# Will this change to a Trainium2 kernel pass its check?

The kernel runs 3 model parts in a row (tinystar, lstm, stablelm) on the 8 cores of one Trainium2 chip. It is written with Tile and Bass and kept as a source tree under src/, which a build step joins into one file. The check builds it, runs it in the instruction-level simulator with the race detector on, and compares the outputs with a reference. The source before the change passes.

## The change

~~~diff
--- a/src/duet.py
+++ b/src/duet.py
@@ -55,22 +55,22 @@
     def pieces(self):
         low, high = (0, 1), (2, 3)
         return (
-            (self.second_drive, self.pump(2), self.drive(1, low), self.turn(3)),
-            (self.drive(1, high), self.own_inputs, self.columns, self.pump(2), self.drive(2, low), self.turn(3)),
-            (self.product(0), self.first_rows, self.pump(2), self.drive(2, high), self.turned_rows(0), self.turn(2)),
-            (self.statistics, self.pump(2), self.drive(3, (0, 1, 2)), self.turn(2)),
-            (self.own_columns, self.pump(2), self.qkv(0), self.drive(3, (3,)), self.turn(2)),
-            (self.pump(2), self.qkv(1), self.product(1), self.rotate, self.turn(2)),
-            (self.queries, self.decode.prepare, self.pump(2), self.scores(0), self.turned_rows(1), self.scores(1), self.rows(0, 1),
+            (self.second_drive, self.pump(3), self.drive(1, low), self.turn(4)),
+            (self.drive(1, high), self.own_inputs, self.columns, self.pump(3), self.drive(2, low), self.turn(2)),
+            (self.product(0), self.first_rows, self.pump(2), self.drive(2, high), self.turned_rows(0), self.turn(4)),
+            (self.statistics, self.pump(3), self.drive(3, (0, 1, 2)), self.turn(2)),
+            (self.own_columns, self.pump(3), self.qkv(0), self.drive(3, (3,))),
+            (self.pump(3), self.qkv(1), self.product(1), self.rotate),
+            (self.queries, self.decode.prepare, self.scores(0), self.pump(3), self.turned_rows(1), self.scores(1), self.rows(0, 1),
              self.weigh(0), self.weigh(1)),
-            (self.pump(2), self.product(2), self.scores(2), self.spread(0), self.spread(1), self.scores(3), self.rows(2, 3), self.mixed(0),
-             self.weigh(2), self.weigh(3), self.mixed(1), self.turned_rows(2)),
+            (self.pump(4), self.scores(2), self.scores(3), self.rows(2, 3), self.spread(0), self.spread(1), self.weigh(2), self.weigh(3),
+             self.qkv(2), self.mixed(0), self.mixed(1), self.spread(2), self.spread(3), self.product(2)),
         )
     def sends(self):
         ls, sl, gather = self.ls, self.sl, self.exchange.gather
         rows = lambda i: lambda: self.outputs.rows(self.exchange, ls, i)
         tokens, store = lambda: self.outputs.tokens(self.exchange, ls), self.outputs
-        return ((), (), (lambda: gather(sl.x[:], ls.first[:]),), (), (rows(0),), (), (rows(1), lambda: store.store_rows(0)), (rows(2), tokens))
+        return ((), (), (lambda: gather(sl.x[:], ls.first[:]),), (), (rows(0),), (), (rows(1), lambda: store.store_rows(0)), (tokens,))
     def run(self, outputs):
         self.outputs = outputs
         lanes, arena, c, ls, sl = self.lanes, self.arena, self.c, self.ls, self.sl
@@ -87,10 +87,11 @@
                 with Section(lanes, "centre") as s:
                     heads.turned(s, arena, c, sl)
         self.mix()
-        outputs.rows(self.exchange, ls, 3)
-        outputs.store_tokens()
         for half in range(2):
             self.exchange.gather(sl.mixall[half][:].rearrange("p r u b -> p r (u b)"), sl.mixt[half][:].rearrange("p u b -> p (u b)"))
+        for i in range(2, 4):
+            outputs.rows(self.exchange, ls, i)
+        outputs.store_tokens()
         for i in range(1, 4):
             outputs.store_rows(i)
         with Section(lanes, "warm") as s:
@@ -105,21 +106,18 @@
     def mix(self):
         d = self.decode
         with Section(self.lanes, "mix") as s:
-            self.stream.pump(s, len(self.stream.loads) - self.stream.sent)
             d.take(s, 0)
             d.take(s, 1)
-            self.product(3)(s)
             d.new_weights(s, 0)
-            d.spread(s, 2)
-            self.qkv(2)(s)
             d.finish(s, 0)
-            d.spread(s, 3)
             d.mix(s, 2)
             d.mix(s, 3)
-            self.turned_rows(3)(s)
             d.new_weights(s, 1)
             d.take(s, 2)
             d.take(s, 3)
             d.finish(s, 1)
+            self.turned_rows(2)(s)
+            self.product(3)(s)
+            self.turned_rows(3)(s)
             s.sp.wait(s.dve, s.dve.n)
 
--- a/src/lstm/cell.py
+++ b/src/lstm/cell.py
@@ -26,7 +26,7 @@
         for k in range(KT):
             last = nc.tensor.matmul(gate(arena, i, t, q), lhsT=p.w_back[:, k, q * P:(q + 1) * P], rhs=state[:, k, :],
                                     start=i + t == 0 and q in (IN, OUT) and k == 0, stop=k == KT - 1, skip_group_check=True)
-            if (q, k) in ((IN, 0), (CELL, KT - 1), (OUT, KT - 1)):
+            if q >= CELL and k == KT - 1:
                 counts.append(s.pe.mark(last))
     s.done(s.pe, p.w_back, arena.pairs[i % 2])
     s.give(p.w_back.name, s.pe)
--- a/src/lstm/project.py
+++ b/src/lstm/project.py
@@ -15,6 +15,7 @@
     for k in range(KT):
         last = nc.tensor.matmul(ps, lhsT=p.w_own[:, k, :], rhs=p.state[i][:, :, k, :], start=k == 0, stop=k == KT - 1)
     s.dve.wait(s.pe, s.pe.mark(last))
+    s.claim(s.dve, "yt read")
     by_core = lambda t: t.rearrange("p (r b) -> p r b", r=8)
     for t in range(2):
         out, x = p.yt[:, t, :].rearrange("p (b r) -> p r b", r=8), by_core(p.xown[:, 2 * i + t, :])
@@ -28,6 +29,7 @@
     ps = arena.bank16(bank)[0:SEQS, 0:2 * P]
     s.claim(s.pe, bank, "yt")
     n = moves.turn(s, c, ps, [p.yt[:, t, :] for t in range(2)])
+    s.give("yt read", s.pe, n)
     s.give(bank, s.act, moves.copy_after(s, s.act, p.y1[i][:].rearrange("p t u -> p (t u)"), ps, (s.pe, n)))
     s.done(s.pe, p.yt, c.ident, arena.pairs[bank // 2])
     s.hand(s.act, p.y1[i])
--- a/src/lstm/steps.py
+++ b/src/lstm/steps.py
@@ -11,20 +11,16 @@
             warm(s, arena, 4, c.ident[:], p.w_back[:, 0, :], 8)
             s.done(s.pe, c.ident)
             cell.drive(s, arena, c, p, 0, (0, 1, 2), (0,))
-            first = most = s.pe.n
+            most = s.pe.n
             cell.drive(s, arena, c, p, 0, (3,), (0,))
             ready = s.pe.n
             s.done(s.pe, state)
         else:
             state = p.state[(n - 1) // 2]
-            first, most, ready = cell.back(s, arena, p, i, t, state[:, (n - 1) % 2])
+            most, ready = cell.back(s, arena, p, i, t, state[:, (n - 1) % 2])
             s.hand(s.pe, state)
         cell.advance(s, arena, p, i, t, most, ready)
-        if n:
-            s.early(s.sp, p.send[1 - t])
-            s.done(s.pe, p.send[1 - t])
-        else:
-            s.sp.wait(s.pe, first)
+        s.sp.wait(s.dve, s.dve.n)
         for piece in pieces:
             piece(s)
     exchange.gather(p.state[i][:, t], p.send[t][:])
--- a/src/schedule.py
+++ b/src/schedule.py
@@ -33,7 +33,7 @@
         for load in loads:
             load.over(slots[slot])
     return [*first, *second[:3], w_back, w_in, h0a, h0b, b_in, w_own, *second[3:], c0, b_row, *keys[:12], *w_q, *w_k, *keys[12:],
-            *values[:10], *w_v, *values[10:], *w_o]
+            *values[:8], *w_v, *values[8:], *w_o]
 def run(tc, ins, outs):
     nc = tc.nc
     arena, lanes = Arena(nc), Lanes(tc, DMAS)
--- a/src/tinystar/layers.py
+++ b/src/tinystar/layers.py
@@ -14,5 +14,5 @@
         if l == 0:
             ffn.run(lanes, arena, c, p, l, stream, exchange, (1, 2, 1))
         else:
-            ffn.run(lanes, arena, c, p, l, stream, exchange, (2, 2, 0), y, tail, lambda s: keys.turn(s, 12))
+            ffn.run(lanes, arena, c, p, l, stream, exchange, (2, 2, 0), y, tail, lambda s: keys.turn(s, 14))
 
~~~

## Review

The change rearranges src/duet.py most heavily. How are the pieces and the sends of src/duet.py written before the change, and which helpers do they call?

~~~text
$ cat -n src/duet.py | sed -n '1,80p'
1	from src.common import norm
2	from src.common.order import Section
3	from src.common.types import Act
4	from src.common.warm import warm
5	from src.lstm import cell, project, start, steps
6	from src.stablelm import attend, heads, load, output
7	class Duet:
8	    def __init__(self, lanes, arena, c, ls, sl, keys, stream, exchange, ins, vectors):
9	        self.lanes, self.arena, self.c, self.ls, self.sl, self.stream, self.exchange = lanes, arena, c, ls, sl, stream, exchange
10	        self.keys, self.decode = keys, attend.Decode(lanes.nc, arena, c, sl)
11	        self.own, self.vectors, self.ins = lanes.dma(), vectors, ins
12	    def turn(self, n):
13	        return lambda s: self.keys.turn(s, n)
14	    def pump(self, n):
15	        return lambda s: self.stream.pump(s, n)
16	    def drive(self, i, quarters, step=(0, 1)):
17	        return lambda s: cell.drive(s, self.arena, self.c, self.ls, i, quarters, step)
18	    def second_drive(self, s):
19	        self.drive(0, range(4), (1,))(s)
20	    def columns(self, s):
21	        load.columns(s, self.arena, self.c, self.sl, 4)
22	    def warm(self, n):
23	        def piece(s):
24	            warm(s, self.arena, 5, self.c.ident[:], self.ls.w_back[:, 0, :], n)
25	            s.done(s.pe, self.c.ident)
26	        return piece
27	    def own_inputs(self, s):
28	        project.own_columns(s, self.c, self.ls, s.dve)
29	    def product(self, i):
30	        return lambda s: project.product(s, self.arena, self.c, self.ls, i, 7)
31	    def turned_rows(self, i):
32	        return lambda s: project.turned(s, self.arena, self.c, self.ls, i, 7)
33	    def first_rows(self, s):
34	        project.first_rows(s, self.arena, self.c, self.ls, 6)
35	    def statistics(self, s):
36	        heads.statistics(s, self.sl)
37	    def own_columns(self, s):
38	        load.own_input(s, self.c, self.sl, self.own)
39	    def qkv(self, part):
40	        return lambda s: heads.project(s, self.arena, self.c, self.sl, part)
41	    def rotate(self, s):
42	        heads.rotate(s, self.sl)
43	    def queries(self, s):
44	        heads.spread(s, self.arena, self.c, self.sl, self.decode)
45	    def scores(self, g):
46	        return lambda s: self.decode.scores(s, g)
47	    def rows(self, *groups):
48	        return lambda s: self.decode.rows(s, *groups)
49	    def weigh(self, g):
50	        return lambda s: self.decode.weigh(s, g)
51	    def spread(self, g):
52	        return lambda s: self.decode.spread(s, g)
53	    def mixed(self, g):
54	        return lambda s: self.decode.mix(s, g)
55	    def pieces(self):
56	        low, high = (0, 1), (2, 3)
57	        return (
58	            (self.second_drive, self.pump(2), self.drive(1, low), self.turn(3)),
59	            (self.drive(1, high), self.own_inputs, self.columns, self.pump(2), self.drive(2, low), self.turn(3)),
60	            (self.product(0), self.first_rows, self.pump(2), self.drive(2, high), self.turned_rows(0), self.turn(2)),
61	            (self.statistics, self.pump(2), self.drive(3, (0, 1, 2)), self.turn(2)),
62	            (self.own_columns, self.pump(2), self.qkv(0), self.drive(3, (3,)), self.turn(2)),
63	            (self.pump(2), self.qkv(1), self.product(1), self.rotate, self.turn(2)),
64	            (self.queries, self.decode.prepare, self.pump(2), self.scores(0), self.turned_rows(1), self.scores(1), self.rows(0, 1),
65	             self.weigh(0), self.weigh(1)),
66	            (self.pump(2), self.product(2), self.scores(2), self.spread(0), self.spread(1), self.scores(3), self.rows(2, 3), self.mixed(0),
67	             self.weigh(2), self.weigh(3), self.mixed(1), self.turned_rows(2)),
68	        )
69	    def sends(self):
70	        ls, sl, gather = self.ls, self.sl, self.exchange.gather
71	        rows = lambda i: lambda: self.outputs.rows(self.exchange, ls, i)
72	        tokens, store = lambda: self.outputs.tokens(self.exchange, ls), self.outputs
73	        return ((), (), (lambda: gather(sl.x[:], ls.first[:]),), (), (rows(0),), (), (rows(1), lambda: store.store_rows(0)), (rows(2), tokens))
74	    def run(self, outputs):
75	        self.outputs = outputs
76	        lanes, arena, c, ls, sl = self.lanes, self.arena, self.c, self.ls, self.sl
77	        start.send_inputs(ls, self.exchange)
78	        with Section(lanes, "start_state") as s:
79	            start.start_state(s, arena, c, ls)
80	            c.table(s, Act.Exp)
~~~

src/duet.py line 2 imports Section from src/common/order.py. Which waits do early, claim, give, hand and done place, and how do they turn into semaphore counts or tile dependencies?

~~~text
$ cat -n src/common/order.py | sed -n '1,76p'
1	class Lane:
2	    def __init__(self, engine, sem):
3	        self.engine, self.sem, self.n, self.seen = engine, sem, 0, {}
4	    def mark(self, inst, by=1):
5	        inst.then_inc(self.sem, by)
6	        self.n += by
7	        return self.n
8	    def wait(self, other, n):
9	        if n > self.seen.get(other, 0):
10	            self.engine.wait_ge(other.sem, n)
11	            self.seen[other] = n
12	    def wait_self(self):
13	        self.wait(self, self.n)
14	class Lanes:
15	    def __init__(self, tc, dmas):
16	        nc = tc.nc
17	        self.tc, self.nc = tc, nc
18	        self.spare = [tc.alloc_semaphore(f"dma{i}") for i in range(dmas)]
19	        self.pe = Lane(nc.tensor, tc.alloc_semaphore("lane_pe"))
20	        self.act = Lane(nc.scalar, tc.alloc_semaphore("lane_act"))
21	        self.dve = Lane(nc.vector, tc.alloc_semaphore("lane_dve"))
22	        self.pool = Lane(nc.gpsimd, tc.alloc_semaphore("lane_pool"))
23	        self.sp = Lane(nc.sync, None)
24	        self.dmas = []
25	    def dma(self):
26	        lane = Lane(None, self.spare.pop(0))
27	        self.dmas.append(lane)
28	        return lane
29	class Section:
30	    def __init__(self, lanes, name):
31	        self.lanes, self.name, self.keys, self.credits, self.arrivals = lanes, name, {}, {}, {}
32	        self.ends, self.hands, self.banks = {}, [], {}
33	        self.pe, self.act, self.dve, self.pool, self.sp = lanes.pe, lanes.act, lanes.dve, lanes.pool, lanes.sp
34	    def _all(self):
35	        return [self.pe, self.act, self.dve, self.pool, self.sp, *self.lanes.dmas]
36	    def __enter__(self):
37	        for lane in self._all():
38	            lane.n, lane.seen = 0, {}
39	        self.guard = self.lanes.tc.tile_critical(name=self.name, done=self.keys)
40	        self.guard.__enter__()
41	        return self
42	    def done(self, lane, *tensors):
43	        self.banks.update({(lane, t.name): (lane.n, t) for t in tensors if t.name.startswith("banks")})
44	        self.ends.setdefault(lane, {}).update((t.name, t) for t in tensors if not t.name.startswith("banks"))
45	    def hand(self, lane, *tensors, skip=0):
46	        self.hands.append((lane, lane.n + skip, tensors))
47	    def alone(self, c, lane, *tensors):
48	        self.hand(lane, *tensors)
49	        lane.mark(lane.engine.copy(c.spark[:], c.minus_half[:]) if lane is self.act else lane.engine.engine_nop())
50	    def early(self, lane, *tensors):
51	        lane.engine.clobber_nop([lane.engine.lower_ap(t[:]) for t in tensors])
52	    def give(self, what, lane, n=None):
53	        self.credits.setdefault(what, []).append((lane, lane.n if n is None else n))
54	    def claim(self, lane, *what):
55	        for one in what:
56	            for other, n in self.credits.pop(one, ()):
57	                lane.wait(other, n)
58	    def arrived(self, lane, tensor):
59	        for dma, n in self.arrivals.get(tensor.name, ()):
60	            lane.wait(dma, n)
61	    def load(self, lane, out, in_, *tensors, engine=None, run=None):
62	        cap = {"max_dma_last_dim": run} if run else {}
63	        n = lane.mark((engine or self.lanes.nc.sync).dma_start(out=out, in_=in_, **cap), 16)
64	        if tensors:
65	            self.done(lane, *tensors)
66	        return n
67	    def __exit__(self, *args):
68	        if args[0] is None:
69	            for (lane, _), (n, bank) in self.banks.items():
70	                self.keys.setdefault((lane.sem, n), []).append(bank[:])
71	            for lane, n, tensors in self.hands:
72	                self.keys.setdefault((lane.sem, min(n, lane.n)), []).extend(t[:] for t in tensors)
73	            for lane in self._all():
74	                if lane.n:
75	                    self.keys.setdefault((lane.sem, lane.n), []).extend(t[:] for t in self.ends.get(lane, {}).values())
76	        return self.guard.__exit__(*args)
~~~

In src/common/order.py lines 36 to 58 counts restart and credits live per Section, so a claim waits just for a give made earlier in that Section. The change claims "yt read" in product and gives it in turned. Which waits order p.yt and the banks in src/lstm/project.py?

~~~text
$ cat -n src/lstm/project.py | sed -n '1,41p'
1	import concourse.bass as bass
2	from src.common import moves
3	from src.common.types import P, Alu
4	from src.lstm.config import AHEAD, FT, KT, PER, SEQS
5	def own_columns(s, c, p, lane):
6	    for i, n in enumerate(AHEAD):
7	        src = p.xt[i][:].rearrange("p r (n f b) -> p n f r b", f=FT, b=PER)[:, :, bass.ds(c.pid % FT, 1)]
8	        out = p.xown[:, i:i + n, :].rearrange("p n (f r b) -> p n f r b", f=1, r=8)
9	        lane.mark((s.lanes.nc.scalar.copy if lane is s.act else s.lanes.nc.vector.tensor_copy)(out, src))
10	    s.done(lane, p.xown, *p.xt)
11	def product(s, arena, c, p, i, bank):
12	    nc = s.lanes.nc
13	    ps = arena.bank(bank)[:, 0:2 * SEQS]
14	    s.claim(s.pe, bank)
15	    for k in range(KT):
16	        last = nc.tensor.matmul(ps, lhsT=p.w_own[:, k, :], rhs=p.state[i][:, :, k, :], start=k == 0, stop=k == KT - 1)
17	    s.dve.wait(s.pe, s.pe.mark(last))
18	    by_core = lambda t: t.rearrange("p (r b) -> p r b", r=8)
19	    for t in range(2):
20	        out, x = p.yt[:, t, :].rearrange("p (b r) -> p r b", r=8), by_core(p.xown[:, 2 * i + t, :])
21	        last = nc.vector.scalar_tensor_tensor(out, by_core(ps[:, t * SEQS:(t + 1) * SEQS]), p.b_own[:, 0:1], x, Alu.add, Alu.add)
22	    n = s.dve.mark(last)
23	    s.give(bank, s.dve)
24	    s.give("yt", s.dve, n)
25	    s.done(s.pe, p.w_own, p.state[i], arena.pairs[bank // 2])
26	    s.done(s.dve, p.yt, p.b_own, p.xown, arena.pairs[bank // 2])
27	def turned(s, arena, c, p, i, bank):
28	    ps = arena.bank16(bank)[0:SEQS, 0:2 * P]
29	    s.claim(s.pe, bank, "yt")
30	    n = moves.turn(s, c, ps, [p.yt[:, t, :] for t in range(2)])
31	    s.give(bank, s.act, moves.copy_after(s, s.act, p.y1[i][:].rearrange("p t u -> p (t u)"), ps, (s.pe, n)))
32	    s.done(s.pe, p.yt, c.ident, arena.pairs[bank // 2])
33	    s.hand(s.act, p.y1[i])
34	    s.done(s.act, arena.pairs[bank // 2])
35	def first_rows(s, arena, c, p, bank):
36	    ps = arena.bank16(bank)[:, 0:P]
37	    s.claim(s.pe, bank, "yt")
38	    n = moves.turn(s, c, ps, [p.yt[:].rearrange("p t b -> p (t b)")[:, 0:P]])
39	    s.give(bank, s.dve, moves.copy_after(s, s.dve, p.first[:], ps, (s.pe, n)))
40	    s.done(s.pe, p.yt)
41	    s.hand(s.dve, p.first)
~~~

In src/lstm/project.py line 24 gives "yt" from dve and line 29 claims it on pe, so in one Section the transposing pass waits for the write; product(2) and turned(2) now fall in step7 and mix. Which banks and credits do scores, weigh and spread use in src/stablelm/attend.py?

~~~text
$ cat -n src/stablelm/attend.py | sed -n '1,80p'
1	from src.common import moves
2	from src.common.types import P, Act, Alu, Axis
3	from src.stablelm.config import CHUNK, E, HEADS, OWN, PARTS, PER, SCALE
4	from src.stablelm.heads import regroup
5	SCORES = MIX = (4, 5, 0, 1)
6	class Decode:
7	    def __init__(self, nc, arena, c, p):
8	        self.nc, self.arena, self.c, self.p = nc, arena, c, p
9	        self.counts = {}
10	    def note(self, s, lane, *key):
11	        self.counts.setdefault((s, *key), []).append((lane, lane.n))
12	    def follow(self, s, lane, *key):
13	        for other, n in self.counts.get((s, *key), ()):
14	            lane.wait(other, n)
15	    def prepare(self, s):
16	        for px in self.p.px:
17	            s.dve.mark(self.nc.vector.memset(px[:], 0.0))
18	        self.note(s, s.dve, "cleared")
19	        s.done(s.dve, *self.p.px)
20	    def scores(self, s, g):
21	        nc, p, bank = self.nc, self.p, SCORES[g]
22	        s.claim(s.pe, bank)
23	        ps = self.arena.bank(bank)[:, 0:P].rearrange("p (h b) -> p h b", b=PER)
24	        for keys in p.keys[PARTS * g:PARTS * (g + 1)]:
25	            s.claim(s.pe, ("turned", keys.name))
26	        self.follow(s, s.pe, "queries")
27	        for b in range(g * PER, (g + 1) * PER):
28	            keys = p.keys[b // CHUNK]
29	            for t in range(2):
30	                last = nc.tensor.matmul(ps[:, :, b % PER], lhsT=keys[:, b % CHUNK, :, t], rhs=p.qx[:, t, :, b], start=b % PER + t == 0,
31	                                        stop=b % PER + t == PER, skip_group_check=True)
32	        s.pe.mark(last)
33	        self.note(s, s.pe, "scored", g)
34	        for keys in p.keys[PARTS * g:PARTS * (g + 1)]:
35	            s.give(keys.name, s.pe)
36	        s.done(s.pe, p.qx, self.arena.pairs[bank // 2], *p.keys[PARTS * g:PARTS * (g + 1)])
37	    def turned_scores(self, g):
38	        return self.arena.bank(SCORES[g])[:, P:2 * P]
39	    def rows(self, s, *groups):
40	        p, counts = self.p, []
41	        for g in groups:
42	            self.follow(s, s.act, "scored", g)
43	            counts.append(moves.copy(s, s.act, p.scores[:, g, :], self.arena.bank(SCORES[g])[:, 0:P]))
44	            s.done(s.act, p.scores, self.arena.pairs[SCORES[g] // 2])
45	        for g, n in zip(groups, counts):
46	            s.pe.wait(s.act, n)
47	            s.pe.mark(self.nc.tensor.transpose(self.turned_scores(g), p.scores[:, g, :], self.c.ident32[:]))
48	            self.note(s, s.pe, "rows", g)
49	            s.done(s.pe, p.scores, self.arena.pairs[SCORES[g] // 2], self.c.ident32)
50	    def weigh(self, s, g):
51	        nc, p, pair = self.nc, self.p, self.arena.pairs[SCORES[g] // 2]
52	        col = lambda i: p.stat[:, i, g:g + 1]
53	        self.follow(s, s.dve, "rows", g)
54	        s.dve.mark(nc.vector.reduce_max(col(1), self.turned_scores(g), axis=Axis.X))
55	        s.dve.wait_self()
56	        n = s.dve.mark(nc.vector.tensor_scalar(col(1), col(1), col(0), -SCALE, Alu.max, Alu.mult))
57	        s.act.wait(s.dve, n)
58	        s.act.mark(nc.scalar.activation(p.weights[:, g, :], self.turned_scores(g), Act.Exp, bias=col(1), scale=SCALE, accum_out=col(3)))
59	        s.act.mark(nc.scalar.activation(col(2), col(0), Act.Exp, bias=col(1), scale=SCALE))
60	        s.give(SCORES[g], s.act)
61	        self.note(s, s.act, "weighed", g)
62	        s.done(s.dve, p.stat, pair)
63	        s.done(s.act, p.stat, p.weights, pair)
64	    def spread(self, s, g):
65	        nc, p = self.nc, self.p
66	        col = lambda i: p.stat[:, i, g:g + 1]
67	        self.follow(s, s.dve, "weighed", g)
68	        s.dve.mark(nc.vector.tensor_tensor(col(4), col(3), col(2), Alu.add))
69	        s.dve.wait_self()
70	        s.dve.mark(nc.vector.reciprocal(col(4), col(4)))
71	        s.dve.wait_self()
72	        s.dve.mark(nc.vector.tensor_scalar(p.weights[:, g, :], p.weights[:, g, :], col(4), None, Alu.mult))
73	        s.dve.mark(nc.vector.tensor_tensor(col(5), col(2), col(4), Alu.mult))
74	        s.dve.wait_self()
75	        s.dve.mark(nc.vector.transpose(p.back[:, g, :], p.weights[:, g, :]))
76	        s.dve.wait_self()
77	        src = p.back[:, g, :].rearrange("p (r s b) -> p r s b", r=2, s=2)
78	        out = p.px[g][:].rearrange("p r (h s) b -> p h r s b", s=2)
79	        s.act.wait(s.dve, s.dve.n)
80	        self.follow(s, s.act, "cleared")
~~~

In src/stablelm/attend.py scores claims banks 4, 5, 0, 1 and gives each keys.name on pe. The change drops the pump in mix. How does pump in src/common/stream.py claim memory and count loads?

~~~text
$ cat -n src/common/stream.py | sed -n '1,45p'
1	RING = 10
2	RUN, LONG = 512, 1536
3	def split(out, in_, n):
4	    return [(out[:, i:i + n], in_[:, i:i + n]) for i in range(0, out.shape[1], n)]
5	class Load:
6	    def __init__(self, tensor, *copies, run=None):
7	        self.tensor, self.copies, self.names, self.run = tensor, copies, [tensor.name], run
8	    def over(self, *tensors):
9	        self.names += [t.name for t in tensors]
10	        return self
11	class Slots:
12	    def __init__(self, tensors):
13	        self.tensors, self.put, self.got = tensors, 0, 0
14	    def free(self, s, *tensors):
15	        s.hand(s.pe, *tensors)
16	        for t in tensors:
17	            s.give(t.name, s.pe)
18	    def load(self, view, run=RUN):
19	        self.put += 1
20	        t = self.tensors[(self.put - 1) % len(self.tensors)]
21	        return Load(t, *split(t[:], view, 1 if run == RUN else 2), run=run)
22	    def halves(self, low, high, run=RUN):
23	        load, n = self.load(low), 1 if run == RUN else 2
24	        half = load.tensor.shape[0] // 2
25	        return Load(load.tensor, *split(load.tensor[0:half], low, n), *split(load.tensor[half:], high, n), run=run)
26	    def take(self):
27	        self.got += 1
28	        return self.tensors[(self.got - 1) % len(self.tensors)]
29	class Stream:
30	    def __init__(self, lanes):
31	        self.lanes = lanes
32	        self.rings = [lanes.dma() for i in range(RING)]
33	        self.loads, self.sent = [], 0
34	    def add(self, loads):
35	        self.loads += loads
36	    def pump(self, s, n=1):
37	        for load in self.loads[self.sent:self.sent + n]:
38	            lane = self.rings[self.sent % RING]
39	            s.sp.wait(lane, lane.n)
40	            s.claim(s.sp, *load.names)
41	            for out, in_ in load.copies:
42	                s.load(lane, out, in_, run=load.run)
43	            s.hand(lane, load.tensor)
44	            s.arrivals.setdefault(load.tensor.name, []).append((lane, lane.n))
45	            self.sent += 1
~~~

Pump counts change in the steps: src/duet.py lines 58 to 66 hold 2 per step and mix sent the rest. The load order in src/schedule.py changes at line 36. Which slot does each load take over?

~~~text
$ cat -n src/schedule.py | sed -n '1,52p'
1	from src.common.arena import Arena
2	from src.common.consts import Consts
3	from src.common.exchange import Exchange
4	from src.common.order import Lanes
5	from src.common.stream import RING, Stream, split
6	from src.duet import Duet
7	from src.outputs import Outputs
8	from src.lstm import load as lstm_load
9	from src.lstm import start as lstm_start
10	from src.lstm.config import STEPS
11	from src.lstm.plan import Plan as LstmPlan
12	from src.stablelm import load as stablelm_load
13	from src.stablelm.keys import Keys
14	from src.stablelm.plan import Plan as StablelmPlan
15	from src.tinystar import layers as tinystar
16	from src.tinystar import load as tinystar_load
17	from src.tinystar.plan import Plan as TinystarPlan
18	SENDS = 2 + 2 * 2 + 2 + STEPS + 1 + 1 + STEPS // 2 + 2 + 2
19	DMAS = RING + 4
20	def all_loads(ins, c, ts, ls, sl):
21	    first, second = tinystar_load.loads(ins, ts, 0), tinystar_load.loads(ins, ts, 1)
22	    keys = stablelm_load.cache(sl.raw, ins["stablelm_k_past"], lambda out, src: split(out, src, 4))
23	    values = stablelm_load.cache(sl.values, ins["stablelm_v_past"], lambda out, src: split(out, src, 4))
24	    w_q, w_k, w_v, w_o = stablelm_load.weights(ins, sl)
25	    slots = ts.slots.tensors
26	    for i, load in enumerate(values[12:]):
27	        load.over(sl.keys[i])
28	    for i, slot in ((0, 5), (2, 2), (4, 3), (6, 4)):
29	        for load in values[i:i + 2]:
30	            load.over(slots[slot])
31	    w_back, w_in, h0a, h0b, c0, b_row, b_in, w_own = lstm_load.loads(ins, c, ls)
32	    for slot, loads in ((0, w_q), (1, w_k), (6, (c0, *w_v))):
33	        for load in loads:
34	            load.over(slots[slot])
35	    return [*first, *second[:3], w_back, w_in, h0a, h0b, b_in, w_own, *second[3:], c0, b_row, *keys[:12], *w_q, *w_k, *keys[12:],
36	            *values[:10], *w_v, *values[10:], *w_o]
37	def run(tc, ins, outs):
38	    nc = tc.nc
39	    arena, lanes = Arena(nc), Lanes(tc, DMAS)
40	    ts, ls, sl = TinystarPlan(arena), LstmPlan(arena), StablelmPlan(arena)
41	    stream = Stream(lanes)
42	    def first(s, c):
43	        tinystar_load.first(s, ins, c, ts, lanes.dma())
44	    c = Consts(lanes, arena, first)
45	    outputs = Outputs(nc, outs, c.pid)
46	    stream.add(all_loads(ins, c, ts, ls, sl))
47	    keys, vectors = Keys(sl), lanes.dma()
48	    buffers = [*(t[:] for t in (*ts.kvall, *ts.htx, ts.partx, *ls.xt, *ls.state, sl.x, *sl.mixall, *sl.y2all)), *outputs.buffers()]
49	    with Exchange(tc, SENDS, buffers) as exchange:
50	        hand_over = lambda s, ready: lstm_start.turned(s, arena, c, ls, ready)
51	        tinystar.run(lanes, arena, c, ts, stream, exchange, ins, vectors, (ls.b_in, sl.bias), ls.y0, hand_over, keys)
52	        Duet(lanes, arena, c, ls, sl, keys, stream, exchange, ins, vectors).run(outputs)
~~~

In src/schedule.py lines 26 and 27 values[12:] take over sl.keys from index 0, and lines 35 and 36 fix the order of the loads; pump in src/common/stream.py claims names on sp inside one Section. How many copies and loads do cache and weights in src/stablelm/load.py return?

~~~text
$ cat -n src/stablelm/load.py | sed -n '1,42p'
1	import concourse.bass as bass
2	from src.common.stream import Load, split
3	from src.common.types import P, Alu
4	from src.stablelm.config import CHUNK, E, GROUPS, KT, OWN, PER
5	def small(s, ins, p, lane):
6	    act = s.lanes.nc.scalar
7	    for n, name in enumerate(("stablelm_g_a", "stablelm_b_a")):
8	        s.load(lane, p.rows[n * KT:(n + 1) * KT, :], ins[name].rearrange("(r p) -> r p", p=P), engine=act)
9	    for n, name in enumerate(("stablelm_b_q", "stablelm_b_k", "stablelm_b_v")):
10	        s.load(lane, p.bias[0:1, n * OWN:(n + 1) * OWN], ins[name].rearrange("(o n) -> o n", o=1), engine=act)
11	    for n, name in enumerate(("stablelm_cos", "stablelm_cos", "stablelm_sin", "stablelm_sin")):
12	        s.load(lane, p.cs16[:, n, :], ins[name][0:1, :].partition_broadcast(P).rearrange("p o n -> p (o n)"), engine=act)
13	    s.done(lane, p.rows, p.bias, p.cs16)
14	def columns(s, arena, c, p, bank):
15	    nc, n = s.lanes.nc, 2 * KT
16	    ps = arena.bank16(bank)[:, 0:n]
17	    k = s.pe.mark(nc.tensor.transpose(ps, p.rows[:], c.ident[0:n, 0:n]))
18	    s.dve.mark(nc.vector.tensor_copy(p.cs[:], p.cs16[:]))
19	    for h in range(2):
20	        rows = slice(h * E, (h + 1) * E)
21	        s.dve.mark(nc.vector.tensor_copy(p.stack[rows, :], c.ident[rows, rows]))
22	    s.dve.mark(nc.vector.memset(p.quarter[:], 0.0))
23	    s.dve.wait_self()
24	    s.dve.mark(nc.vector.tensor_scalar(p.cs[:, 2, :], p.cs[:, 2, :], -1.0, None, Alu.mult))
25	    for g in range(GROUPS):
26	        rows = slice(g * PER, (g + 1) * PER)
27	        s.dve.mark(nc.vector.tensor_copy(p.place[rows, :], c.ident[rows, rows]))
28	        s.dve.mark(nc.vector.memset(p.quarter[rows, g:g + 1], 1.0))
29	    s.dve.wait(s.pe, k)
30	    s.dve.mark(nc.vector.tensor_copy(p.vec[:], ps))
31	    s.done(s.pe, p.rows, arena.pairs[bank // 2])
32	    s.done(s.dve, p.vec, p.cs, p.cs16, p.stack, p.place, p.quarter, c.ident, arena.pairs[bank // 2])
33	def cache(tensors, src, copies):
34	    view = lambda b: src[b:b + CHUNK].rearrange("b h (hi lo) e -> (h hi) b (lo e)", lo=4)
35	    return [Load(t, *copies(t[:], view(CHUNK * i))) for i, t in enumerate(tensors)]
36	def weights(ins, p):
37	    view = lambda name, ks: ins["stablelm_w_" + name].rearrange("(k p) n -> p k n", p=P)[:, ks]
38	    halves = (slice(0, KT // 2), slice(KT // 2, KT))
39	    return [[Load(t, *split(t[:, ks], view(name, ks), 4)) for ks in halves] for t, name in zip((*p.w, p.w_o), "qkvo")]
40	def own_input(s, c, p, lane):
41	    src = p.x[:].rearrange("b (q r) n -> b q (r n)", r=2)[:, bass.ds(c.pid % 4, 1), :]
42	    s.load(lane, p.xown[:], src.rearrange("b q n -> b (q n)"), p.xown, p.x)
~~~

The counts returned by cache and weights decide which load each pump sends, and where those tensors lie decides what they overwrite. Which offsets does src/stablelm/plan.py give to raw, keys, values and the weights?

~~~text
$ cat -n src/stablelm/plan.py | sed -n '1,55p'
1	from src.common.types import BF16, F32, P
2	from src.stablelm.config import BATCH, CHUNK, GROUPS, HALF, HEADS, KT, OWN, PER, ROT, RUN
3	KB = 1024
4	VALUES = (("ring", 45 * KB), ("ring", 18 * KB), ("ring", 27 * KB), ("ring", 36 * KB), ("raw", 0), ("ring", 0), ("keys", 0), ("keys", 8 * KB))
5	class Plan:
6	    def __init__(self, arena):
7	        const = arena.region("const", skip=14 * KB + 512)
8	        self.rows = const.take("sl_rows", [2 * KT, P], BF16)
9	        self.vec = const.take("sl_vec", [P, 2 * KT], F32)
10	        self.bias = const.take("sl_bias", [P, 3 * OWN], BF16)
11	        self.cs16 = const.take("sl_cs16", [P, 4, ROT], BF16)
12	        self.cs = const.take("sl_cs", [P, 4, ROT], F32)
13	        self.stack = const.take("sl_stack", [P, OWN // HEADS], BF16)
14	        self.place = const.take("sl_place", [P, PER], F32)
15	        self.quarter = const.take("sl_quarter", [P, GROUPS], F32)
16	        self.w = [arena.region("ring", skip=skip * KB).take(f"sl_w{n}", [P, KT, OWN], BF16) for n, skip in (("q", 0), ("k", 9), ("v", 54))]
17	        self.w_o = arena.region("ring", skip=9 * KB).take("sl_w_o", [P, KT, OWN], BF16)
18	        keys = arena.region("keys")
19	        self.keys = [keys.take(f"sl_k{i}", [P, CHUNK, P, 2], BF16) for i in range(BATCH // CHUNK)]
20	        keys = arena.region("keys", skip=P)
21	        self.raw = [keys.take(f"sl_raw{i}", [P, CHUNK, RUN], BF16) for i in range(BATCH // CHUNK)]
22	        places = [(name, skip + at) for name, skip in VALUES for at in (0, 4 * KB)]
23	        self.values = [arena.region(name, skip=skip).take(f"sl_v{i}", [P, CHUNK, RUN], BF16) for i, (name, skip) in enumerate(places)]
24	        early = arena.region("act")
25	        self.x = early.take("sl_x", [P, 8, P], BF16)
26	        self.xown = early.take("sl_xown", [P, OWN], BF16)
27	        self.st = early.take("sl_st", [P, 2, 6], F32)
28	        self.mv = early.take("sl_mv", [P, 2], F32)
29	        self.rstd = early.take("sl_rstd", [P, 1], F32)
30	        self.stat = early.take("sl_stat", [P, 8, GROUPS], F32)
31	        self.ht = arena.region("act", skip=26112).take("sl_ht", [P, KT, P], BF16)
32	        early = arena.region("act", skip=26112 + 4 * KB)
33	        self.qkv = early.take("sl_qkv", [P, 3 * OWN], F32)
34	        self.rot = early.take("sl_rot", [P, 2, 8 * 2 * ROT], F32)
35	        self.qd = early.take("sl_qd", [P, OWN], BF16)
36	        self.qx = early.take("sl_qx", [P, 2, HEADS, BATCH], BF16)
37	        assert early.at <= arena.region("act", skip=36 * KB).at
38	        late = arena.region("act", skip=8 * KB)
39	        self.y2all = [late.take(f"sl_y2all{i}", [P, 8, OWN], BF16) for i in range(2)]
40	        self.xn = arena.region("act", skip=43904).take("sl_xn", [P, HALF], BF16)
41	        dead = arena.region("const", skip=2 * KB)
42	        self.scores = dead.take("sl_scores", [P, GROUPS, P], F32)
43	        self.back = dead.take("sl_back", [P, GROUPS, P], BF16)
44	        self.weights = dead.take("sl_weights", [P, GROUPS, P], BF16)
45	        self.px = [dead.take(f"sl_px{g}", [P, 2, 8, PER], BF16) for g in range(GROUPS)]
46	        self.conv = dead.take("sl_conv", [P, 2, P], F32)
47	        assert dead.at <= arena.region("const", skip=11 * KB).at
48	        late = arena.region("act", skip=16 * KB)
49	        self.m1 = late.take("sl_m1", [P, HEADS, P], BF16)
50	        self.mix32 = late.take("sl_mix32", [P, OWN], F32)
51	        self.mixb = late.take("sl_mixb", [P, OWN], BF16)
52	        self.mixt = [late.take(f"sl_mixt{i}", [P, 2, P // 2], BF16) for i in range(2)]
53	        self.y2 = [late.take(f"sl_y2{i}", [P, OWN], BF16) for i in range(2)]
54	        late = arena.region("act", skip=3 * KB)
55	        self.mixall = [late.take(f"sl_mixall{i}", [P, 8, 2, P // 2], BF16) for i in range(2)]
~~~

In src/stablelm/plan.py lines 4 and 18 to 23 raw and keys share the region keys, and values 12 to 15 lie at keys offsets 0 to 12 KB, values 10 and 11 at ring 0 and 4 KB, where w_q lies. In src/schedule.py lines 21 to 36 the list starts with tinystar loads, so the loads sent before step0 decide what each later pump sends. How many loads does src/tinystar/load.py return for a layer?

~~~text
$ cat -n src/tinystar/load.py | sed -n '1,55p'
1	import concourse.bass as bass
2	from src.common.stream import LONG, RUN, Load
3	from src.common.types import P, Alu
4	from src.tinystar.config import B_A, B_KV, B_M, B_Q, B_UP, BLOCKS, D, E, G_A, G_M, HEADS, KT, SCALE
5	def first(s, ins, c, p, lane):
6	    view = ins["tinystar_x"].rearrange("(i c) d -> i c d", c=8)[:, bass.ds(c.pid, 1), :]
7	    return s.load(lane, p.tokens[:], view.rearrange("i c d -> i (c d)"), p.tokens)
8	def key_value_weights(ins, p, l):
9	    view = lambda name: ins[name][l, :, :].rearrange("(p k) n -> p k n", k=KT)
10	    return Load(p.wkv[l], (p.wkv[l][:, :, 0:E], view("tinystar_w_k")), (p.wkv[l][:, :, E:P], view("tinystar_w_v")))
11	def first_vectors(s, ins, p, l, lane, engine=None):
12	    load = lambda out, in_: s.load(lane, out, in_, engine=engine)
13	    for at, name in ((G_A, "g_a"), (B_A, "b_a")):
14	        load(p.vec16[l][:, at:at + KT], ins["tinystar_" + name][l, :].rearrange("(p k) -> p k", k=KT))
15	    heads = ins["tinystar_b_q"][l, :].rearrange("(h e) -> h e", e=E)
16	    for h, name in enumerate(("b_k", "b_v")):
17	        cols = slice(h * E, (h + 1) * E)
18	        load(p.vrows[l][0:HEADS, cols], heads)
19	        load(p.vrows[l][HEADS:HEADS + 1, cols], ins["tinystar_" + name][l:l + 1, :])
20	    s.done(lane, p.vrows[l], p.vec16[l])
21	def other_vectors(s, ins, p, l, lane):
22	    load = lambda out, in_: s.load(lane, out, in_)
23	    for at, name in ((G_M, "g_m"), (B_M, "b_m")):
24	        load(p.other16[l][:, at - G_M:at - G_M + KT], ins["tinystar_" + name][l, :].rearrange("(p k) -> p k", k=KT))
25	    up = ins["tinystar_b_up"][l, :].rearrange("(b p k) -> p b k", p=P, k=KT)
26	    load(p.other16[l][:, B_UP - G_M:].rearrange("p (b k) -> p b k", k=KT), up)
27	    for h, name in enumerate(("b_o", "b_down")):
28	        load(p.rows[l][0:1, h * D:(h + 1) * D], ins["tinystar_" + name][l:l + 1, :])
29	    s.done(lane, p.rows[l], p.other16[l])
30	def first_columns(s, arena, c, p, l, bank, lane):
31	    nc = s.lanes.nc
32	    n = HEADS + 1
33	    ps = arena.bank16(bank)[:, 0:n]
34	    s.pe.wait(lane, lane.n)
35	    k = s.pe.mark(nc.tensor.transpose(ps, p.vrows[l][:], c.ident[0:n, 0:n]))
36	    s.done(s.pe, p.vrows[l])
37	    s.dve.wait(lane, lane.n)
38	    s.dve.mark(nc.vector.tensor_copy(p.vec[l][:, 0:G_M], p.vec16[l][:]))
39	    s.dve.wait(s.pe, k)
40	    s.dve.mark(nc.vector.tensor_scalar(p.vec[l][:, B_Q:B_KV], ps[:, 0:HEADS], SCALE, None, Alu.mult))
41	    s.dve.mark(nc.vector.tensor_copy(p.vec[l][:, B_KV:B_KV + 1], ps[:, HEADS:n]))
42	    s.done(s.dve, p.vec[l], p.vec16[l])
43	def other_columns(s, p, l):
44	    s.dve.mark(s.lanes.nc.vector.tensor_copy(p.vec[l][:, G_M:B_Q], p.other16[l][:]))
45	    s.done(s.dve, p.vec[l], p.other16[l])
46	def blocks(ins, p, l):
47	    view = lambda name: ins[name][l, :, :].rearrange("(p k) n -> p k n", k=KT)
48	    up = view("tinystar_w_up")
49	    down = ins["tinystar_w_down"][l, :, :].rearrange("(b p k) n -> b p k n", p=P, k=KT)
50	    w_o = ins["tinystar_w_o"][l, :, :].rearrange("(u k e) n -> u e k n", u=2, e=E)
51	    loads = [p.slots.load(view("tinystar_w_q"), LONG), p.slots.halves(w_o[0], w_o[1], LONG if l else RUN)]
52	    run = RUN if l else LONG
53	    return loads + [p.slots.load(up[:, :, b * D:(b + 1) * D], run) for b in range(BLOCKS)] + [p.slots.load(down[b], run) for b in range(BLOCKS)]
54	def loads(ins, p, l):
55	    return [key_value_weights(ins, p, l), *blocks(ins, p, l)]
~~~

The load list of one tinystar layer in src/tinystar/load.py is one key-value load, two loads, and twice BLOCKS loads. Where is pump called, with what counts, and which values have CHUNK and PARTS?

~~~text
$ grep -rnE 'pump\(|^BLOCKS|^CHUNK|^PARTS|^PER|^KT|^BATCH|^OWN|^GROUPS|^FT|^SEQS|^RUN|keys\.turn|\bturn\(s, 1|^STEPS|^IN|^D\b|^D,' src
src/duet.py:13:        return lambda s: self.keys.turn(s, n)
src/duet.py:14:    def pump(self, n):
src/duet.py:15:        return lambda s: self.stream.pump(s, n)
src/duet.py:58:            (self.second_drive, self.pump(2), self.drive(1, low), self.turn(3)),
src/duet.py:59:            (self.drive(1, high), self.own_inputs, self.columns, self.pump(2), self.drive(2, low), self.turn(3)),
src/duet.py:60:            (self.product(0), self.first_rows, self.pump(2), self.drive(2, high), self.turned_rows(0), self.turn(2)),
src/duet.py:61:            (self.statistics, self.pump(2), self.drive(3, (0, 1, 2)), self.turn(2)),
src/duet.py:62:            (self.own_columns, self.pump(2), self.qkv(0), self.drive(3, (3,)), self.turn(2)),
src/duet.py:63:            (self.pump(2), self.qkv(1), self.product(1), self.rotate, self.turn(2)),
src/duet.py:64:            (self.queries, self.decode.prepare, self.pump(2), self.scores(0), self.turned_rows(1), self.scores(1), self.rows(0, 1),
src/duet.py:66:            (self.pump(2), self.product(2), self.scores(2), self.spread(0), self.spread(1), self.scores(3), self.rows(2, 3), self.mixed(0),
src/duet.py:82:            self.keys.turn(s, 6)
src/duet.py:108:            self.stream.pump(s, len(self.stream.loads) - self.stream.sent)
src/tinystar/layers.py:17:            ffn.run(lanes, arena, c, p, l, stream, exchange, (2, 2, 0), y, tail, lambda s: keys.turn(s, 12))
src/tinystar/config.py:3:KT = D // 128
src/tinystar/config.py:5:BLOCKS = UT // KT
src/tinystar/config.py:10:PARTS = (slice(0, 512), slice(512, D))
src/tinystar/config.py:11:GROUPS, PER = 3, 4
src/tinystar/start.py:37:        stream.pump(s, 2)
src/tinystar/project.py:66:        stream.pump(s, loads)
src/tinystar/ffn.py:71:        stream.pump(s, loads[0])
src/tinystar/ffn.py:96:        stream.pump(s, loads[1])
src/tinystar/ffn.py:109:        stream.pump(s, loads[2])
src/tinystar/attend.py:133:        stream.pump(s, loads)
src/common/stream.py:2:RUN, LONG = 512, 1536
src/common/stream.py:36:    def pump(self, s, n=1):
src/common/types.py:6:GROUPS = [list(range(CORES))]
src/lstm/config.py:1:STEPS, SEQS, HID = 8, 96, 1024
src/lstm/config.py:2:KT = HID // 128
src/lstm/config.py:3:FT = 6
src/lstm/config.py:5:IN, FORGET, CELL, OUT = range(4)
src/stablelm/config.py:1:BATCH, D, HEADS, E, PAST = 128, 2048, 4, 64, 128
src/stablelm/config.py:3:KT = D // 128
src/stablelm/config.py:4:OWN = HEADS * E
src/stablelm/config.py:5:RUN = 4 * E
src/stablelm/config.py:6:GROUPS, PER = 4, 32
src/stablelm/config.py:7:CHUNK = 8
src/stablelm/config.py:8:PARTS = PER // CHUNK
~~~

The grep gave BATCH=128, CHUNK=8 and PARTS=4, so the stablelm caches hold 16 loads each, and ffn.py pumps (1, 2, 1) and (2, 2, 0) for the two layers. Which counts does src/tinystar/layers.py pass to project and attend, so that the number of loads sent before step0 follows?

~~~text
$ cat -n src/tinystar/layers.py | sed -n '1,17p'
1	from src.tinystar import attend, ffn, project, start
2	from src.tinystar.config import E, LAYERS
3	def run(lanes, arena, c, p, stream, exchange, ins, vectors, rows, y, tail, keys):
4	    gap = start.run(lanes, arena, c, p, stream, ins, vectors, (*p.rows, *rows))
5	    for l in range(LAYERS):
6	        project.run(lanes, arena, c, p, l, stream, (1, 0)[l])
7	        exchange.gather(p.kvall[l][:], p.kv[:])
8	        if l == 0:
9	            start.later(lanes, arena, c, p, ins, gap, vectors)
10	        attend.run(lanes, arena, c, p, l, stream, (13, 14)[l])
11	        if l == 0:
12	            start.second_vectors(lanes, arena, c, p)
13	            lanes.nc.gpsimd.memset(p.qt[E:E + 1, :, :], 0.0)
14	        if l == 0:
15	            ffn.run(lanes, arena, c, p, l, stream, exchange, (1, 2, 1))
16	        else:
17	            ffn.run(lanes, arena, c, p, l, stream, exchange, (2, 2, 0), y, tail, lambda s: keys.turn(s, 12))
~~~

The pump terms 2+1+13+14+1+2+1+2+2 likely give 38 loads before step0 and 24 after. The credit "yt read" rests on the count that turn returns. Does turn in src/common/moves.py mark the last transpose, and which count does copy_after return?

~~~text
$ cat -n src/common/moves.py | sed -n '1,15p'
1	from src.common.types import P
2	def turn(s, c, out, tiles, rows=slice(0, P)):
3	    n, at = rows.stop - rows.start, 0
4	    for t in tiles:
5	        cols = t.shape[-1]
6	        last = s.lanes.nc.tensor.transpose(out[0:cols, at:at + n], t, c.ident[rows, rows])
7	        at += n
8	    return s.pe.mark(last)
9	def copy(s, lane, out, in_):
10	    nc = s.lanes.nc
11	    return lane.mark((nc.scalar.copy if lane is s.act else nc.vector.tensor_copy)(out, in_))
12	def copy_after(s, lane, out, in_, *counts):
13	    for other, n in counts:
14	        lane.wait(other, n)
15	    return copy(s, lane, out, in_)
~~~

moves.turn marks the last transpose, so "yt read" covers both reads of yt. The pump bodies in src/tinystar (start.py, ffn.py, attend.py and project.py) were not read beyond the lines of the grep. Does the changed kernel pass the check?

## Verdict

1. The change moves loads, key turns, qkv(2), spread and sends between Sections and drops the pump in mix. 24 loads likely remain at step0, and the new pumps send 3+3+2+3+3+3+3+4=24, so w_o goes out in step7. The pump bodies in src/tinystar were not opened and weigh as a small open risk.
2. Bytes: values 10 and 11 lie over w_q, last read in step4, and load in steps 5 and 6. w_v loads in step4, before qkv(2) in step7. Values 12 and 13 load in step6 over keys 0 and 1; scores(0) now stands before pump, and its give makes sp wait.
3. yt: product(3) now follows turned(2) in mix. The claim of "yt read" adds no wait: just before it dve waits for the product's own pe mark, whose count is later than that of the transposes. Bank 7 passes by give and claim.
4. The heaviest risk, reuse of bytes by early loads, comes out ordered.

Forecast: passes.

## The check

~~~text
tile_stack_tinystar_lstm_stablelm.py: 35 modules, 1684 lines
Relative error of output 0 in the simulator: 4.565e-03
Relative error of output 1 in the simulator: 4.891e-03
Relative error of output 2 in the simulator: 5.973e-03
1 passed
~~~

## What the pass rests on

The changed kernel passed with one build and three outputs under 6e-03 error. The "yt read" claim looks doubled: in src/lstm/project.py bank 7 already orders the transposes before the vector write. The load of sl_v12 over sl_k0 in step6 has just the keys claim. Does taking that claim away fail the check?

values 12 and 13 lie on the bytes of keys 0 and 1 (src/stablelm/plan.py lines 4 and 18 to 23), and the changed step6 loads them in the same Section in which scores(0) reads those keys. The over call in src/schedule.py line 27 makes pump claim the keys names, so the SP queue waits for the marked matmuls of scores(0). Without it the load can start once the vector engine has written p.send, while scores(0) is still to read the keys, so nothing orders the DMA write and the matmul read.

~~~diff
--- a/src/schedule.py
+++ b/src/schedule.py
@@ -24,7 +24,7 @@
     w_q, w_k, w_v, w_o = stablelm_load.weights(ins, sl)
     slots = ts.slots.tensors
     for i, load in enumerate(values[12:]):
-        load.over(sl.keys[i])
+        pass
     for i, slot in ((0, 5), (2, 2), (4, 3), (6, 4)):
         for load in values[i:i + 2]:
             load.over(slots[slot])
~~~

The build should pass; the simulator should stop with a RaceCondition between the load of sl_v12 or sl_v13 and the scores(0) matmuls on sl_k0 or sl_k1.

~~~text
tile_stack_tinystar_lstm_stablelm.py: 35 modules, 1684 lines
E   concourse.bass_interp.WorkerRaceCondition: Worker process crashed during simulation: 2 (exit code 1), 4 (exit code 1), 5 (exit code 1), 6 (exit code 1)
E   Worker 2 raised bass_rust.RaceCondition: Single-core race (core 1)
E   WRITE(timed_kernel/sl_v12_230) without proper synchronization with prior op READ(timed_kernel/sl_k0_186) which is PE instruction #1485, but this WRITE is only synchronized with PE instructions through #1481. The current op is SDMA packets on HWDGE queue of SP (qSPDynamicHW) engines 0,1,2,3,4,5,6,7,8,9,10,11,12,13,14,15 (#168 on engine 0).
E   Prior Instruction I-3841 :  PE Matmult wait:S[lane_act]>=183 out=[dt.float32@banks45_set:[[1024, 128], [32, 4]]] in=[dt.bfloat16@timed_kernel/sl_qx_244_set:[[1024, 128], [128, 4]], dt.bfloat16@timed_kernel/sl_k0_186_set:[[2048, 128], [2, 128]]] start_tensor_calc=True stop_tensor_calc=False tile_size=(128, 128) tile_position=(0, 0)  layer=timed_kernel
E   Current Instruction I-3907 :  SP DMACopy wait:S[dma6]>=240 out=[dt.bfloat16@timed_kernel/sl_v12_230_set:[[2048, 128], [256, 4], [1, 256]]] in=[dt.bfloat16@stablelm_v_past_set+3145728:[[256, 128], [32768, 4], [1, 256]]] queue=qSPDynamicHW mode=Copy oob_is_err=True cce_op=AluOpType.bypass single_packet=False ant_dge_precooked=True  update:S[dma6]+=16 layer=timed_kernel
E   Prior READ AP: PhysicalAccessPattern(ap=[[2048, 128], [2, 128]], offset=0, dtype=dt.bfloat16, dynamic_ap_info=None, memref='timed_kernel/sl_k0_186', memsetref='timed_kernel/sl_k0_186_set', shape_register=None, bass_ap=None)
E   Current WRITE AP: PhysicalAccessPattern(ap=[[2048, 128], [256, 4], [1, 256]], offset=0, dtype=dt.bfloat16, dynamic_ap_info=None, memref='timed_kernel/sl_v12_230', memsetref='timed_kernel/sl_v12_230_set', shape_register=None, bass_ap=None)
E   Shadow view of prior READ:1414
E   Shadow view of current WRITE:1576
E   Prior Instruction Traceback:
E     File "test_sim_stack_tinystar_lstm_stablelm.py", line 1161, in test_tile_stack_tinystar_lstm_stablelm
E       _rtest()
E     File "test_sim_stack_tinystar_lstm_stablelm.py", line 867, in test_tile_stack_tinystar_lstm_stablelm
E       _ret = tile_stack_tinystar_lstm_stablelm_kernel(tc, ins, outs)
E     File "src/main.py:10, in tile_stack_tinystar_lstm_stablelm_kernel
E       schedule__run(tc, ins, outs)
E     File "src/schedule.py:52, in schedule__run
E       duet__Duet(lanes, arena, c, ls, sl, keys, stream, exchange, ins, vectors).run(outputs)
E     File "src/duet.py:84, in run
E       lstm_steps__run(lanes, arena, c, ls, n, self.exchange, pieces, sends)
E     File "src/lstm/steps.py:25, in lstm_steps__run
E       piece(s)
E     File "src/duet.py:46, in <lambda>
E       return lambda s: self.decode.scores(s, g)
E     File "src/stablelm/attend.py:30, in scores
E       last = nc.tensor.matmul(ps[:, :, b % stablelm_config__PER], lhsT=keys[:, b % stablelm_config__CHUNK, :, t], rhs=p.qx[:, t, :, b], start=b % stablelm_config__PER + t == 0,
E   Current Instruction Traceback:
E     File "test_sim_stack_tinystar_lstm_stablelm.py", line 1161, in test_tile_stack_tinystar_lstm_stablelm
E       _rtest()
E     File "test_sim_stack_tinystar_lstm_stablelm.py", line 867, in test_tile_stack_tinystar_lstm_stablelm
E       _ret = tile_stack_tinystar_lstm_stablelm_kernel(tc, ins, outs)
E     File "src/main.py:10, in tile_stack_tinystar_lstm_stablelm_kernel
E       schedule__run(tc, ins, outs)
E     File "src/schedule.py:52, in schedule__run
E       duet__Duet(lanes, arena, c, ls, sl, keys, stream, exchange, ins, vectors).run(outputs)
E     File "src/duet.py:84, in run
E       lstm_steps__run(lanes, arena, c, ls, n, self.exchange, pieces, sends)
E     File "src/lstm/steps.py:25, in lstm_steps__run
E       piece(s)
E     File "src/duet.py:15, in <lambda>
...
E     File "src/common/order.py:63, in load
E       n = lane.mark((engine or self.lanes.nc.sync).dma_start(out=out, in_=in_, **cap), 16)
E   caused by RuntimeError: in instruction I-3907: OpDebugInfo(OpDebugInfoData { op_name: None, tensorizer_id: None, filename: Some("tile_stack_tinystar_lstm_stablelm.py"), lineno: Some(112), bass_funcname: Some("common_order__Section.load"), kernel_name: Some("test_tile_stack_tinystar_lstm_stablelm:timed_kernel"), 
E   (The other workers' errors are in this exception's `raised`, and on stderr.)
1 failed
~~~

## Why

In the changed src/duet.py, step6 runs scores(0) before pump(3), and the pump counts likely put the load of sl_v12, which shares bytes with sl_k0, in that same Section. In src/schedule.py, over adds the sl.keys name to the load; scores in src/stablelm/attend.py gives that name for PE, and pump in src/common/stream.py claims it on SP before the DMA. With the over line taken out, the run stopped with a RaceCondition: the write of sl_v12 was synchronized with PE through #1481, while #1485 read sl_k0. No run isolates the other moves, such as the "yt read" claim.

To carry away: loads of values over keys held with the over line in place, and failed where its removal left the write of sl_v12 unordered with the PE read of sl_k0.

Read before the verdict: src/duet.py:1-80, src/common/order.py:1-76, src/lstm/project.py:1-41, src/stablelm/attend.py:1-80, src/common/stream.py:1-45, src/schedule.py:1-52, src/stablelm/load.py:1-42, src/stablelm/plan.py:1-55, src/tinystar/load.py:1-55, src/tinystar/layers.py:1-17, src/common/moves.py:1-15.
